# Will this change to a Trainium2 kernel pass its check?

The kernel runs 3 model parts in a row (tinystar, lstm, stablelm) on the 8 cores of one Trainium2 chip. It is written with Tile and Bass and kept as a source tree under src/, which a build step joins into one file. The check builds it, runs it in the instruction-level simulator with the race detector on, and compares the outputs with a reference. The source before the change passes.

## The change

~~~diff
--- a/src/stablelm/config.py
+++ b/src/stablelm/config.py
@@ -10,5 +10,5 @@
 PIECES = 16
 PER = SEQS // PIECES
 KEYS_BY = (("t1.att", 3), ("t1.up", 7), ("t1.down", 12), ("hand", 16))
-VALUES_BY = (("qkv", 4), ("scores", 12), ("values", 16))
+VALUES_BY = (("qkv", 3), ("scores", 14), ("values", 16))
 
--- a/src/stablelm/plan.py
+++ b/src/stablelm/plan.py
@@ -3,7 +3,7 @@
 def regions():
     piece = c.PER * 256 * 2
     out = [
-        Region("s.wqkv", c.KB * 3 * c.SHARD * 2, "hand", "early"),
+        Region("s.wqkv", c.KB * 3 * c.SHARD * 2, "hand", "qkv"),
         Region("s.wo", c.KB * c.SHARD * 2, "values", "end"),
         Region("s.rows", 3 * c.SHARD * 2, "begin", "qkv"),
         Region("s.stack", 128 * 2, "begin", "begin"),
~~~

## Review

The change moves the end of region s.wqkv from early to qkv and alters the cut points in VALUES_BY. This look asks which files src/ holds, so that the users of both can be found.

~~~text
$ wc -l src/*
    1 src/NAME
  206 src/build.py
   56 src/common/arena.py
   27 src/common/consts.py
   12 src/common/env.py
   33 src/common/exchange.py
   36 src/common/norm.py
   12 src/common/order.py
   27 src/common/stream.py
   10 src/common/types.py
   19 src/lstm/config.py
   50 src/lstm/layer.py
   45 src/lstm/load.py
   51 src/lstm/output.py
   24 src/lstm/plan.py
   46 src/lstm/step.py
   11 src/main.py
  122 src/schedule.py
  103 src/stablelm/attend.py
   13 src/stablelm/config.py
   72 src/stablelm/layer.py
   61 src/stablelm/load.py
   37 src/stablelm/plan.py
   74 src/stablelm/qkv.py
  139 src/tinystar/attend.py
   17 src/tinystar/config.py
   81 src/tinystar/layer.py
   67 src/tinystar/load.py
   39 src/tinystar/masks.py
   14 src/tinystar/mlp.py
   40 src/tinystar/plan.py
   38 src/tinystar/project.py
 1583 total
~~~

The listing shows 32 files, among them the changed files src/stablelm/config.py and src/stablelm/plan.py. This look asks which regions the plan places and what life each one has.

~~~text
$ cat -n src/stablelm/plan.py | sed -n '1,37p'
1	from src.common.arena import Region
2	from src.stablelm import config as c
3	def regions():
4	    piece = c.PER * 256 * 2
5	    out = [
6	        Region("s.wqkv", c.KB * 3 * c.SHARD * 2, "hand", "early"),
7	        Region("s.wo", c.KB * c.SHARD * 2, "values", "end"),
8	        Region("s.rows", 3 * c.SHARD * 2, "begin", "qkv"),
9	        Region("s.stack", 128 * 2, "begin", "begin"),
10	        Region("s.cols", 32 * 4, "begin", "qkv"),
11	        Region("s.turn", 2 * c.TURN * 4, "begin", "qkv"),
12	        Region("s.x", c.WIDTH * 2, "early", "end"),
13	        Region("s.hat", c.HALF * 2, "qkv", "qkv"),
14	        Region("s.h", c.KB * c.SEQS * 2, "qkv", "qkv"),
15	        Region("s.qk", 2 * c.SHARD * 4, "qkv", "qkv"),
16	        Region("s.prod", c.SHARD * 4, "qkv", "qkv"),
17	        Region("s.by0", 2 * 128 * 4, "qkv", "qkv"),
18	        Region("s.by1", 2 * 128 * 4, "qkv", "qkv"),
19	        Region("s.val", c.SHARD * 4, "qkv", "values"),
20	        Region("s.qdup", 2 * c.SHARD * 2, "qkv", "qkv"),
21	        Region("s.qz", c.SEQS * 8 * 2, "hand", "scores"),
22	        Region("s.pz", c.SEQS * 16 * 2, "scores", "values"),
23	        Region("s.sc", c.RES * c.SEQS * 4, "scores", "scores"),
24	        Region("s.e", c.RES * c.SEQS * 4, "scores", "values"),
25	        Region("s.p", c.RES * c.SEQS * 2, "scores", "values"),
26	        Region("s.new", c.SHARD * 4, "values", "values"),
27	        Region("s.half", c.HEADS * c.SEQS * 4, "values", "values"),
28	        Region("s.odd", c.HEADS * c.SEQS * 4, "values", "values"),
29	        Region("s.mix", 2 * c.SEQS * 2, "values", "values"),
30	        Region("s.all", 16 * c.SEQS * 2, "t1.up", "end"),
31	        Region("s.y", c.SHARD * 2, "values", "end"),
32	        Region("s.res", c.SHARD * 2, "qkv", "end"),
33	    ]
34	    since = lambda table, i: next(stage for stage, n in table if i < n)
35	    out += [Region(f"s.k{i}", piece, since(c.KEYS_BY, i), "scores") for i in range(c.PIECES)]
36	    out += [Region(f"s.v{i}", piece, since(c.VALUES_BY, i), "values") for i in range(c.PIECES)]
37	    return out
~~~

The plan's regions were requested just before. This look asks how src/common/arena.py turns the two life names into addresses and which orders it sets between regions that share bytes.

~~~text
$ cat -n src/common/arena.py | sed -n '1,56p'
1	import random
2	from dataclasses import dataclass
3	from src.common.types import BANK_BYTES
4	SBUF_BYTES = 186 * 1024
5	ALIGN = 64
6	TRIES = 20000
7	@dataclass(frozen=True)
8	class Region:
9	    name: str
10	    bytes: int
11	    first: str
12	    last: str
13	def first_fit(order):
14	    placed, where = [], {}
15	    for name, size, first, last in order:
16	        offset = 0
17	        for lo, hi in sorted((o, o + s) for o, s, b, e in placed if b <= last and first <= e):
18	            if offset + size <= lo:
19	                break
20	            offset = max(offset, hi)
21	        placed.append((offset, size, first, last))
22	        where[name] = offset
23	    return where, max(o + s for o, s, _, _ in placed)
24	def layout(regions, stages, limit):
25	    at = {s: n for n, s in enumerate(stages)}
26	    order = [(r.name, -(-r.bytes // ALIGN) * ALIGN, at[r.first], at[r.last]) for r in regions]
27	    assert len({r[0] for r in order}) == len(order), "arena: a region is listed twice"
28	    order.sort(key=lambda r: (-r[3], r[2], -r[1]))
29	    where, high = first_fit(order)
30	    rand = random.Random(0)
31	    for _ in range(TRIES):
32	        if high <= limit:
33	            return where
34	        other = order[:]
35	        other.insert(rand.randrange(len(other)), other.pop(rand.randrange(len(other))))
36	        there, top = first_fit(other)
37	        if top <= high:
38	            order, where, high = other, there, top
39	    raise ValueError(f"arena: the plan needs {high} bytes, {limit} are there")
40	class Arena:
41	    def __init__(self, tc, stack, regions, stages):
42	        self.tc, self.nc = tc, tc.nc
43	        self.regions = {r.name: r for r in regions}
44	        self.where = layout(regions, stages, SBUF_BYTES)
45	        self.sbuf = stack.enter_context(tc.sbuf_pool(name="arena", bufs=1))
46	        self.psum = stack.enter_context(tc.psum_pool(name="banks", bufs=1))
47	    def tile(self, name, shape, dtype):
48	        size = dtype_bytes(dtype)
49	        for n in shape[1:]:
50	            size *= n
51	        assert size <= self.regions[name].bytes, f"{name}: {size} bytes asked, {self.regions[name].bytes} planned"
52	        return self.sbuf.tile(list(shape), dtype, name=name.replace(".", "_"), tag=name, offset=self.where[name])
53	    def bank(self, first, shape, dtype, name="acc"):
54	        return self.psum.tile(list(shape), dtype, name=f"{name}_b{first}", tag=f"bank{first}", offset=first * BANK_BYTES)
55	def dtype_bytes(dtype):
56	    return {"bfloat16": 2, "float32": 4, "int32": 4, "uint32": 4}[str(dtype).split(".")[-1]]
~~~

The arena source was requested just before. This look asks where src/stablelm/layer.py sets the points early, qkv, scores and values.

~~~text
$ cat -n src/stablelm/layer.py | sed -n '1,72p'
1	from src.common.types import BF16, F32, P
2	from src.stablelm import config as c
3	from src.stablelm import attend, qkv
4	from src.stablelm.load import Keys, Weights, cache_piece
5	class StableLm:
6	    def __init__(self, env, ins):
7	        self.env, self.ins, self.w = env, ins, Weights(env, ins)
8	        self.ys = env.nc.dram_tensor("ys", [P, 8, c.SHARD], BF16)[:, :, :]
9	        self.keys, self.values = Keys(env, ins["stablelm_k_past"]), []
10	    def shared(self):
11	        self.all = self.env.arena.tile("s.all", [P, 8, 2, c.SEQS], BF16)
12	        return [self.all[:], self.ys]
13	    def begin(self):
14	        self.w.biases()
15	    def open(self):
16	        self.qz = self.env.arena.tile("s.qz", [P, c.HEADS, 2, c.SEQS], BF16)
17	        self.env.nc.gpsimd.memset(self.qz[:], 0.0)
18	    def chain(self, block, store_x, trail, out):
19	        env, nc, w = self.env, self.env.nc, self.w
20	        x = env.arena.tile("s.x", [P, c.WIDTH], BF16)
21	        for half in range(2):
22	            for k in range(0, 8, 4):
23	                block.trail(half, range(k, k + 4), trail)
24	                yield 1.1
25	            block.store(half, x)
26	        store_x(x)
27	        env.stream.issue(self.value_loads("qkv"))
28	        nc.gpsimd.tensor_copy(x[:, c.HALF :], x[:, 0 : c.HALF])
29	        res = env.arena.tile("s.res", [P, c.SHARD], BF16)
30	        nc.scalar.dma_start(out=res[:], in_=x[:, env.ds(env.pid * c.SHARD, c.SHARD)])
31	        hat = qkv.norm_rows(env, x)
32	        yield None
33	        h = qkv.norm_turned(env, w, hat)
34	        yield None
35	        qk, val = yield from qkv.project(env, w, h)
36	        qkv.rotate(env, w, qk)
37	        dup = qkv.double_queries(env, qk)
38	        snew = qkv.new_scores(env, qk)
39	        env.stream.issue(self.value_loads("scores"))
40	        yield None
41	        qkv.turn_queries(env, dup, self.qz)
42	        yield "keys"
43	        sc = yield from attend.scores(env, self.qz, self.keys.pieces)
44	        pz = env.arena.tile("s.pz", [P, 2, c.HEADS, 2, c.SEQS], BF16)
45	        nc.gpsimd.memset(pz[:], 0.0)
46	        env.stream.issue(self.value_loads("values"))
47	        env.stream.issue(w.out_loads())
48	        s = attend.turn_scores(env, sc)
49	        p, pnew = attend.softmax(env, s, snew)
50	        yield None
51	        attend.turn_weights(env, p, pz)
52	        half = attend.new_values(env, pnew, val)
53	        yield None
54	        accs = yield from attend.products(env, self.values, pz)
55	        mix = attend.combine(env, accs, half)
56	        env.exchange.gather(self.all[:].rearrange("p r k b -> p r (k b)"), mix[:].rearrange("p k b -> p (k b)"))
57	        yield None
58	        acc = env.arena.bank(5, [P, c.SHARD], F32, "y")
59	        for k in range(c.KB):
60	            nc.tensor.matmul(acc[:], lhsT=self.all[:, k // 2, k % 2, :], rhs=w.o[:, k, :], start=k == 0, stop=k == c.KB - 1)
61	        y = env.arena.tile("s.y", [P, c.SHARD], BF16)
62	        nc.vector.tensor_add(y[:], acc[:], res[:])
63	        yield 2.0
64	        nc.scalar.dma_start(out=self.ys[:, 0, :], in_=y[:])
65	        env.exchange.to_first(self.ys, y[:])
66	        env.exchange.store(out, self.ys.rearrange("b r n -> b (r n)"))
67	    def value_loads(self, stage):
68	        while len(self.values) < dict(c.VALUES_BY)[stage]:
69	            i = len(self.values)
70	            load = cache_piece(self.env, self.ins["stablelm_v_past"], f"s.v{i}", i)
71	            self.values.append(load[0])
72	            yield load
~~~

Those lines showed the value loads issued at lines 27, 39 and 46 of src/stablelm/layer.py, and first-fit placement with lives in stages. This look asks where s.wqkv is read in src/stablelm/qkv.py and which tiles and banks stand around it.

~~~text
$ cat -n src/stablelm/qkv.py | sed -n '1,74p'
1	from src.common.norm import gain_bias, normalize, row_stats, turn_rows
2	from src.common.types import ALU, AX, BF16, F32, P
3	from src.stablelm import config as c
4	BANKS = (4, 5)
5	def norm_rows(env, x):
6	    mean, rstd = row_stats(env, x, (slice(0, 512), slice(512, 1024)), c.EPS)
7	    hat = env.arena.tile("s.hat", [P, c.HALF], BF16)
8	    normalize(env, hat, x, mean, rstd, 512)
9	    return hat
10	def norm_turned(env, w, hat):
11	    h = env.arena.tile("s.h", [P, c.KB, P], BF16)
12	    for i, engine in enumerate(("dve", "act")):
13	        turned = env.arena.bank(BANKS[i], [P, 4, P], BF16, "turned")
14	        turn_rows(env.nc, turned, hat, env.consts.ident[:], range(4 * i, 4 * i + 4))
15	        for j in range(8):
16	            k = 4 * i + j % 4 + 8 * (j // 4)
17	            gain_bias(env.nc, engine, h[:, k, :], turned[:, j % 4, :], w.cols[:, k : k + 1], w.cols[:, 16 + k : 17 + k])
18	    return h
19	def project(env, w, h):
20	    nc, arena = env.nc, env.arena
21	    qk = arena.tile("s.qk", [P, 2, c.HEADS, c.HEAD], F32)
22	    val = arena.tile("s.val", [P, c.HEADS, c.HEAD], F32)
23	    for bank, part in zip(BANKS, (slice(0, 2), slice(2, 3))):
24	        n = part.stop - part.start
25	        acc = arena.bank(bank, [P, n, c.SHARD], F32, "qkv")
26	        nc.tensor.matmul(acc[:], lhsT=env.consts.ones[0:1, :], rhs=w.rows[:, part, :], start=True, stop=False)
27	        for k in range(c.KB):
28	            nc.tensor.matmul(acc[:], lhsT=h[:, k, :], rhs=w.qkv[:, k, part, :], start=False, stop=k == c.KB - 1)
29	            if k % 4 == 3:
30	                yield 0.55 * n
31	        flat = acc[:].rearrange("b i n -> b (i n)")
32	        if n == 2:
33	            nc.vector.tensor_copy(qk[:].rearrange("b i h e -> b (i h e)"), flat)
34	        else:
35	            nc.scalar.copy(val[:].rearrange("b h e -> b (h e)"), flat)
36	    return qk, val
37	def rotate(env, w, qk):
38	    nc = env.nc
39	    v = qk[:].rearrange("b i h e -> b (i h) e")
40	    pair = v[:, :, 0 : 2 * c.TURN].rearrange("b g (two n) -> b g two n", two=2)
41	    shape = [P, 8, 2, c.TURN]
42	    by = []
43	    for i in range(2):
44	        t = env.arena.tile(f"s.by{i}", shape, F32)
45	        angle = w.turn[:, i, :].unsqueeze(1).unsqueeze(1).broadcast_to(shape)
46	        nc.vector.tensor_tensor(t[:], pair, angle, op=ALU.mult)
47	        by.append(t)
48	    nc.vector.tensor_sub(pair[:, :, 0, :], by[0][:, :, 0, :], by[1][:, :, 1, :])
49	    nc.vector.tensor_add(pair[:, :, 1, :], by[0][:, :, 1, :], by[1][:, :, 0, :])
50	def new_scores(env, qk):
51	    nc = env.nc
52	    prod = env.arena.tile("s.prod", [P, c.HEADS, c.HEAD], F32)
53	    nc.gpsimd.tensor_tensor(prod[:], qk[:, 0], qk[:, 1], op=ALU.mult)
54	    out = env.small([P, c.HEADS], F32, "snew")
55	    nc.vector.tensor_reduce(out[:], prod[:], axis=AX.X, op=ALU.add)
56	    return out
57	def double_queries(env, qk):
58	    dup = env.arena.tile("s.qdup", [P, c.HEADS, 2, c.HEAD], BF16)
59	    env.nc.vector.tensor_copy(dup[:, :, 0, :], qk[:, 0])
60	    env.nc.scalar.copy(dup[:, :, 1, :], qk[:, 0])
61	    return dup
62	def turn_queries(env, dup, qz):
63	    nc = env.nc
64	    for i in range(2):
65	        turned = env.arena.bank(BANKS[i], [P, 2, P], BF16, "qt")
66	        for h in range(2):
67	            nc.tensor.transpose(turned[:, h, :], dup[:, 2 * i + h].rearrange("b two e -> b (two e)"), env.consts.ident[:])
68	        heads = slice(2 * i, 2 * i + 2)
69	        for r in range(2):
70	            rows = slice(64 * r, 64 * r + 64)
71	            if i:
72	                nc.scalar.copy(qz[rows, heads, r], turned[rows])
73	            else:
74	                nc.vector.tensor_copy(qz[rows, heads, r], turned[rows])
~~~

The projection source was requested just before. This look asks in which order src/schedule.py runs the stages and the stream of loads.

~~~text
$ cat -n src/schedule.py | sed -n '1,62p'
1	from contextlib import ExitStack
2	from src.common import consts
3	from src.common.arena import Arena
4	from src.common.env import Env
5	from src.common.exchange import Exchange
6	from src.common.order import by_hand
7	from src.common.stream import Stream
8	from src.common.types import BF16, P
9	from src.lstm import config as lstm_config
10	from src.lstm import plan as lstm_plan
11	from src.lstm.layer import Lstm
12	from src.stablelm import plan as stablelm_plan
13	from src.stablelm.layer import StableLm
14	from src.tinystar import plan as tinystar_plan
15	from src.tinystar.layer import TinyStar
16	STAGES = ["begin", "t0.att", "t0.up", "t0.down", "t1.att", "t1.up", "t1.down", "hand", "early", "qkv", "scores", "values", "end"]
17	GAP = 3.0
18	def regions():
19	    return consts.regions() + tinystar_plan.regions() + lstm_plan.regions() + stablelm_plan.regions()
20	def run(tc, ins, outs):
21	    with ExitStack() as stack:
22	        env = Env(tc, stack, Arena(tc, stack, regions(), STAGES))
23	        env.consts = consts.Consts(env.arena)
24	        env.stream = Stream(env)
25	        tiny, lstm, stable = TinyStar(env, ins), Lstm(env, ins), StableLm(env, ins)
26	        y0 = tc.nc.dram_tensor("y0_rows", [P, 8, 768], BF16)[:, :, :]
27	        y1 = tc.nc.dram_tensor("y1_parts", [P, 8, 5 * P], BF16)[:, :, :]
28	        env.exchange = Exchange(env)
29	        env.exchange.open(tiny.shared(), 2)
30	        tokens(env, tiny, lstm, stable, ins, [y0, y1])
31	        steps(env, tiny, lstm, stable, y0, y1, outs)
32	        env.exchange.close()
33	def tokens(env, tiny, lstm, stable, ins, homes):
34	    w, stream = tiny.w, env.stream
35	    tiny.begin(ins)
36	    stream.issue(w[0].query_loads())
37	    stream.hold(tiny.project(0))
38	    for loads in (w[0].out_loads, w[0].up_loads, w[0].down_loads, w[1].query_loads, w[1].out_loads):
39	        stream.issue(loads())
40	    tiny.attend(0)
41	    lstm.begin()
42	    stable.begin()
43	    stream.issue(w[1].up_loads())
44	    tiny.mlp_up(0)
45	    stream.issue(w[1].down_loads())
46	    tiny.mlp_down(0)
47	    stream.hold(tiny.project(1))
48	    stream.issue(lstm.w.gate_loads())
49	    stream.issue(lstm.w.out_loads())
50	    stream.issue(stable.keys.loads("t1.att"))
51	    tiny.attend(1)
52	    env.exchange.open(lstm.shared() + stable.shared() + homes, 15)
53	    stream.issue(stable.keys.loads("t1.up"))
54	    tiny.mlp_up(1)
55	    stream.issue(stable.keys.loads("t1.down"))
56	    tiny.mlp_down(1)
57	def steps(env, tiny, lstm, stable, y0, y1, outs):
58	    nc = env.nc
59	    keys = stable.keys.turn()
60	    def run(chain, spare):
61	        for cost in chain:
62	            if cost is None:
~~~

The first part of src/schedule.py was requested just before. This look asks which constants src/stablelm/config.py sets, since region sizes depend on them.

~~~text
$ cat -n src/stablelm/config.py | sed -n '1,13p'
1	from src.common.types import P
2	SEQS, WIDTH, HEADS, HEAD, PAST = 128, 2048, 4, 64, 128
3	SHARD = HEADS * HEAD
4	KB = WIDTH // P
5	HALF = 1024
6	EPS = 1e-06
7	SCALE = 0.125
8	TURN = 8
9	RES = 4
10	PIECES = 16
11	PER = SEQS // PIECES
12	KEYS_BY = (("t1.att", 3), ("t1.up", 7), ("t1.down", 12), ("hand", 16))
13	VALUES_BY = (("qkv", 4), ("scores", 12), ("values", 16))
~~~

Line 27 of src/stablelm/layer.py issues loads before project reads w.qkv, and line 39 issues loads before turn_queries reads dup. s.qdup ends at stage qkv. Placement decides whether pieces share bytes with s.qdup, so this look asks which regions src/lstm/plan.py adds and how long they live.

~~~text
$ cat -n src/lstm/plan.py | sed -n '1,24p'
1	from src.common.arena import Region
2	from src.lstm import config as c
3	def regions():
4	    x = c.SLOTS * c.X_BLOCKS * c.CHUNK * 2
5	    return [
6	        Region("l.win", c.KB * 512 * 2, "t1.att", "values"),
7	        Region("l.wback", c.KB * 512 * 2, "t1.att", "values"),
8	        Region("l.wo", c.KB * c.HIDDEN * 2, "t1.att", "early"),
9	        Region("l.rows", c.HIDDEN * 2, "begin", "early"),
10	        Region("l.gates", 128 * 2, "begin", "values"),
11	        Region("l.pick", 4 * c.PAIR * 2, "begin", "values"),
12	        Region("l.h0raw", c.HIDDEN * 2, "begin", "begin"),
13	        Region("l.h0", c.KB * c.SEQS * 2, "begin", "early"),
14	        Region("l.c0raw", 128 * 2, "begin", "begin"),
15	        Region("l.cell", c.SEQS * 4, "begin", "end"),
16	        Region("l.xown", 2 * c.X_BLOCKS * c.CHUNK * 2, "hand", "hand"),
17	        Region("l.x0", x, "t1.up", "early"),
18	        Region("l.x1", x, "t1.up", "values"),
19	        Region("l.trail", c.KB * c.ROWS * 2, "t1.up", "end"),
20	        Region("l.slice", 2 * c.SLOTS * c.CHUNK * 2, "early", "end"),
21	        Region("l.part", 5 * 128 * 2, "values", "end"),
22	        Region("l.wos", c.KB * 128 * 2, "early", "end"),
23	        Region("l.bos", 128 * 2, "begin", "end"),
24	    ]
~~~

The regions of the LSTM were requested just before. This look asks which regions src/tinystar/plan.py adds and whether any outlives the stage hand.

~~~text
$ cat -n src/tinystar/plan.py | sed -n '1,40p'
1	from src.common.arena import Region
2	from src.tinystar import config as c
3	def regions():
4	    out = [
5	        Region("t.x", c.WIDTH * 4, "begin", "t1.down"),
6	        Region("t.xin", c.WIDTH * 2, "begin", "t0.att"),
7	        Region("t.hat", c.WIDTH * 2, "begin", "t1.up"),
8	        Region("t.h", c.WIDTH * 2, "begin", "t1.up"),
9	        Region("t.q", c.HEADS * 128 * 2, "begin", "t1.att"),
10	        Region("t.own", 2 * 128 * 2, "begin", "t1.att"),
11	        Region("t.v", 10 * 128 * 2, "begin", "t1.att"),
12	        Region("t.mix", c.WIDTH * 2, "begin", "t1.att"),
13	        Region("t.hid", c.HIDDEN * 2, "t0.up", "t1.down"),
14	        Region("t.which", 16 * 64 * 4, "begin", "begin"),
15	        Region("t.inv0", 2048, "begin", "t1.att"),
16	        Region("t.inv1", 2048, "begin", "t1.att"),
17	        Region("t.tri", 2 * 64 * 2, "begin", "t1.att"),
18	        Region("t.kv", 8 * 128 * 2, "begin", "t1.att"),
19	        Region("t.raw0", 8 * 256 * 2, "begin", "t0.att"),
20	        Region("t.raw1", 8 * 256 * 2, "begin", "t1.att"),
21	        Region("t.rows", c.LAYERS * c.WIDTH * 2, "begin", "t1.down"),
22	        Region("t.cols0", 128 * 4, "begin", "t1.down"),
23	        Region("t.cols1", 128 * 4, "begin", "t1.down"),
24	        Region("t.stack0", 128 * 2, "begin", "begin"),
25	        Region("t.stack1", 128 * 2, "begin", "begin"),
26	        Region("t.out", c.WIDTH * 2, "hand", "early"),
27	    ]
28	    out += [Region(f"t.p{i}", 1024, "begin", "t1.att") for i in range(6)]
29	    att = [("begin", "t0.att"), ("begin", "t1.att")]
30	    up = [("begin", "t0.up"), ("t0.up", "t1.up")]
31	    down = [("begin", "t0.down"), ("t0.down", "t1.down")]
32	    for l in range(c.LAYERS):
33	        out += [
34	            Region(f"t.wq{l}", c.KB * c.WIDTH * 2, *att[l]),
35	            Region(f"t.wkv{l}", c.KB * 2 * c.HEAD * 2, *att[l]),
36	            Region(f"t.wo{l}", c.KB * c.WIDTH * 2, *att[l]),
37	        ]
38	        out += [Region(f"t.wup{l}.{i}", c.HIDDEN * 2, *up[l]) for i in range(c.PIECES)]
39	        out += [Region(f"t.wdown{l}.{i}", c.DOWN_BLOCKS * c.WIDTH * 2, *down[l]) for i in range(c.PIECES)]
40	    return out
~~~

The regions of the first block were requested just before. This look asks which constant regions src/common/consts.py adds to the same arena.

~~~text
$ cat -n src/common/consts.py | sed -n '1,27p'
1	from src.common.arena import Region
2	from src.common.types import ALU, BANK_F32, BF16, F32, P
3	NEVER = -(2.0**100)
4	def regions():
5	    return [
6	        Region("const.ident", P * 2, "begin", "end"),
7	        Region("const.ident32", P * 4, "begin", "end"),
8	        Region("const.ones", P * 2, "begin", "end"),
9	        Region("const.power", 4, "begin", "end"),
10	        Region("const.wide", BANK_F32 * 2, "begin", "end"),
11	    ]
12	class Consts:
13	    def __init__(self, arena):
14	        nc = arena.nc
15	        self.ident32 = arena.tile("const.ident32", [P, P], F32)
16	        nc.gpsimd.memset(self.ident32[:], 1.0)
17	        diagonal(nc, self.ident32[:], ALU.is_equal, 0.0)
18	        self.ident = arena.tile("const.ident", [P, P], BF16)
19	        nc.vector.tensor_copy(self.ident[:], self.ident32[:])
20	        self.ones = arena.tile("const.ones", [P, P], BF16)
21	        nc.vector.memset(self.ones[:], 1.0)
22	        self.wide = arena.tile("const.wide", [P, BANK_F32], BF16)
23	        nc.vector.memset(self.wide[:], 1.0)
24	        self.power = arena.tile("const.power", [P, 1], F32)
25	        nc.vector.memset(self.power[:], -0.5)
26	def diagonal(nc, t, op, fill, sign=1):
27	    nc.gpsimd.affine_select(out=t, in_=t, pattern=[[-sign, t.shape[-1]]], compare_op=op, fill=fill, base=0, channel_multiplier=sign)
~~~

The constant regions were requested just before. This look asks for the numbers in src/lstm/config.py that the sizes of the LSTM regions use.

~~~text
$ cat -n src/lstm/config.py | sed -n '1,19p'
1	from src.common.types import P
2	STEPS, SEQS, HIDDEN = 8, 96, 1024
3	ROWS = STEPS * SEQS
4	PAIR = 2 * SEQS
5	KB = HIDDEN // P
6	X_BLOCKS = 6
7	CHUNK, SLOTS = 64, 8
8	SKIP = 4
9	GATES = (0, 1, 3, 2)
10	ROW_BLOCKS = ROWS // P
11	def runs(first, count):
12	    out = []
13	    for n in range(count):
14	        half, slot = divmod(SKIP + first + n, SLOTS)
15	        if out and out[-1][0] == half:
16	            out[-1][2] += 1
17	        else:
18	            out.append([half, slot, 1, n])
19	    return out
~~~

The LSTM numbers were requested just before. This look asks for the numbers in src/tinystar/config.py that the sizes of its regions use.

~~~text
$ cat -n src/tinystar/config.py | sed -n '1,17p'
1	from src.common.types import P
2	LAYERS = 2
3	TOKENS, WIDTH, HEADS, HEAD, HIDDEN = 1024, 768, 12, 64, 3072
4	EPS = 1e-05
5	SCALE = 0.125
6	CHUNK = 64
7	CHUNKS = TOKENS // CHUNK
8	KB = WIDTH // P
9	HB = HIDDEN // P
10	PIECES = 6
11	DOWN_BLOCKS = HB // PIECES
12	GROUP = 4
13	GROUPS = HEADS // GROUP
14	MASK_ROW, PEAK_ROW = 64, 96
15	COL = dict(g_a=(0, KB, P), b_a=(12, KB, P), b_k=(24, 1, HEAD), b_v=(26, 1, HEAD), g_m=(0, KB, P), b_m=(12, KB, P), b_up=(24, HB, P))
16	STACKS = ("g_a", "b_a", "b_k", "b_v"), ("g_m", "b_m", "b_up")
17	ROW = dict(b_q=0, b_o=32, b_down=64)
~~~

By the read sizes, default first-fit puts the fifth t.wup1 piece at 187072 to 193216, above 190464, so the seeded search runs. Peaks by stage fit 190464 bytes, but the seeded search was not computed. The question for the check is whether a layout is found and its new neighbours hold.

## Verdict

1. The change keeps s.wqkv (24576 bytes) live through qkv, moves s.v3 to stage scores and moves s.v12 and s.v13 from values to scores.
2. Before, s.wqkv ended at early although project (src/stablelm/qkv.py line 28) reads it after line 27 of src/stablelm/layer.py issued pieces and after s.h was written. A placement of s.h on it would have blocked. The longer life removes that danger.
3. Pieces issued at line 39 may lie on s.qdup, read at line 41; those transposes need no later piece. Likely no cycle.
4. Memory: the live sum at scores rises by two pieces, 8192 bytes, from 179136 to 187328, below 190464. At t1.up it stays 190080. Plain first-fit exceeds the limit both before (191168 or more) and after (199360), so the seeded search of src/common/arena.py decides. Its result was not computed: open, the heaviest risk.
5. Weighed together, a layout likely exists and is found, and the waits hold: passes.

Forecast: passes.

## The check

~~~text
tile_stack_tinystar_lstm_stablelm.py: 30 modules, 1408 lines
Relative error of output 0 in the simulator: 4.519e-03
Relative error of output 1 in the simulator: 4.793e-03
Relative error of output 2 in the simulator: 5.906e-03
1 passed
~~~

## What the pass rests on

The check printed 1 passed, so the layout search found a placement and its neighbours hold. The printed lines do not show the offsets. This call asks whether the late issue of pieces 3 to 13, at line 39 of src/stablelm/layer.py, is what keeps their bytes safe.

The plan lets s.v3 to s.v13 share bytes with tiles of stage qkv, and line 39 of src/stablelm/layer.py issues these pieces after those tiles are written. The patch issues them at line 27 and leaves the placement alone. A tile such as s.h, s.qk or s.qdup on a piece's bytes then has its first write after the piece's load, and must wait for the last use of the piece in products. That use needs scores from the same tile, so the build should find a cycle.

~~~diff
--- a/src/stablelm/layer.py
+++ b/src/stablelm/layer.py
@@ -24,7 +24,7 @@
                 yield 1.1
             block.store(half, x)
         store_x(x)
-        env.stream.issue(self.value_loads("qkv"))
+        env.stream.issue(self.value_loads("scores"))
         nc.gpsimd.tensor_copy(x[:, c.HALF :], x[:, 0 : c.HALF])
         res = env.arena.tile("s.res", [P, c.SHARD], BF16)
         nc.scalar.dma_start(out=res[:], in_=x[:, env.ds(env.pid * c.SHARD, c.SHARD)])
~~~

Deadlock reported by the Tile scheduler at the build: a tile of stage qkv, likely s.hat, s.h or s.qk, waits for the release of a value piece among s.v3 to s.v13.

~~~text
tile_stack_tinystar_lstm_stablelm.py: 30 modules, 1408 lines
E   concourse.bass_interp.DeadlockException: Deadlock detected!
E   Tile s_pz_3678 (needed by I-3679, InstMemset from src/stablelm/layer.py:45) is waiting for a slot of tag 's.pz' of pool 'arena' (bufs=1); live tiles on the bytes of that tag's free slots: s_wqkv_2291.
E   Tile s_v3_2829 (needed by I-4894, InstRemoteWaitInc from src/common/stream.py:15) is waiting for a slot of tag 's.v3' of pool 'arena' (bufs=1); live tiles on the bytes of that tag's free slots: s_wqkv_2291.
E   Tile s_v5_2839 (needed by I-4904, InstRemoteWaitInc from src/common/stream.py:15) is waiting for a slot of tag 's.v5' of pool 'arena' (bufs=1); live tiles on the bytes of that tag's free slots: s_wqkv_2291.
E   Tile s_v6_2844 (needed by I-4909, InstRemoteWaitInc from src/common/stream.py:15) is waiting for a slot of tag 's.v6' of pool 'arena' (bufs=1); live tiles on the bytes of that tag's free slots: s_wqkv_2291.
E   Tile s_v8_2854 (needed by I-4919, InstRemoteWaitInc from src/common/stream.py:15) is waiting for a slot of tag 's.v8' of pool 'arena' (bufs=1); live tiles on the bytes of that tag's free slots: s_wqkv_2291.
E   Tile s_v12_2874 (needed by I-4939, InstRemoteWaitInc from src/common/stream.py:15) is waiting for a slot of tag 's.v12' of pool 'arena' (bufs=1); live tiles on the bytes of that tag's free slots: s_wqkv_2291.
E   Tile s_v14_3680 (needed by I-4949, InstRemoteWaitInc from src/common/stream.py:15) is waiting for a slot of tag 's.v14' of pool 'arena' (bufs=1); live tiles on the bytes of that tag's free slots: s_k0_1426.
E   Tile s_v15_3685 (needed by I-4954, InstRemoteWaitInc from src/common/stream.py:15) is waiting for a slot of tag 's.v15' of pool 'arena' (bufs=1); live tiles on the bytes of that tag's free slots: s_k14_2281, s_k9_1980.
E   Tile s_wo_3690 (needed by I-4959, InstRemoteWaitInc from src/common/stream.py:15) is waiting for a slot of tag 's.wo' of pool 'arena' (bufs=1); live tiles on the bytes of that tag's free slots: s_k11_1990, s_k7_1970, s_k9_1980.
E   Tile kt_b6_2920 (needed by I-2921, InstMatmult from src/stablelm/load.py:55) is waiting for a slot of tag 'bank6' of pool 'banks' (bufs=1); all of that tag's slots are held by kt_b6_2900.
E   Tile s_hat_2895 (needed by I-2896, InstTensorScalarPtr from src/common/norm.py:16) is waiting for a slot of tag 's.hat' of pool 'arena' (bufs=1); live tiles on the bytes of that tag's free slots: s_v7_2849.
E   If the tiles on a line above must be live at the same time, raise bufs= for their tag or give some of them another tag.
E   If tiles on the same bytes must be live at the same time, give one of them other bytes, for example with offset= or a larger ring window.
Core 0 deadlocked waiting for tile slot s_pz_3678 (space=SB, bytes=524288, tag=Some("s.pz_arena_95")) in I-3679
Core 0 deadlocked waiting for tile slot s_v3_2829 (space=SB, bytes=524288, tag=Some("s.v3_arena_95")) in I-4894
Core 0 deadlocked waiting for tile slot s_v5_2839 (space=SB, bytes=524288, tag=Some("s.v5_arena_95")) in I-4904
Core 0 deadlocked waiting for tile slot s_v6_2844 (space=SB, bytes=524288, tag=Some("s.v6_arena_95")) in I-4909
Core 0 deadlocked waiting for tile slot s_v8_2854 (space=SB, bytes=524288, tag=Some("s.v8_arena_95")) in I-4919
Core 0 deadlocked waiting for tile slot s_v12_2874 (space=SB, bytes=524288, tag=Some("s.v12_arena_95")) in I-4939
Core 0 deadlocked waiting for tile slot s_v14_3680 (space=SB, bytes=524288, tag=Some("s.v14_arena_95")) in I-4949
Core 0 deadlocked waiting for tile slot s_v15_3685 (space=SB, bytes=524288, tag=Some("s.v15_arena_95")) in I-4954
Core 0 deadlocked waiting for tile slot s_wo_3690 (space=SB, bytes=1048576, tag=Some("s.wo_arena_95")) in I-4959
Core 0 deadlocked waiting for tile slot kt_b6_2920 (space=PSUM, bytes=262144, tag=Some("bank6_banks_98")) in I-2921
Core 0 deadlocked waiting for tile slot s_hat_2895 (space=SB, bytes=262144, tag=Some("s.hat_arena_95")) in I-2896
(cores stuck: [0]; every core's waits and its program are in check.log)
1 failed
~~~

## Why

The changed kernel passed with s.v3 to s.v13 issued at line 39 of src/stablelm/layer.py, after the code that writes s.hat and reads s.wqkv. In the run that issued them at line 27, with the plan untouched, Tile's scheduler stopped the build: s.hat waited for bytes held by s.v7, whose last use is in products, which comes after s.hat; s.v3, s.v5, s.v6, s.v8 and s.v12 waited for bytes held by s.wqkv, which project reads after s.hat is written. The runs do not isolate the longer life of s.wqkv in src/stablelm/plan.py or the new piece counts.

The pattern to carry away: value pieces planned from stage scores held when issued after the projection, and in the changed kernel failed when issued before s.hat was written.

Read before the verdict: src/stablelm/plan.py:1-37, src/common/arena.py:1-56, src/stablelm/layer.py:1-72, src/stablelm/qkv.py:1-74, src/schedule.py:1-62, src/stablelm/config.py:1-13, src/lstm/plan.py:1-24, src/tinystar/plan.py:1-40, src/common/consts.py:1-27, src/lstm/config.py:1-19, src/tinystar/config.py:1-17.
